# Will this change to a Trainium2 kernel pass its check?

The kernel runs 3 model parts in a row (pythia, phi, minicpm) on the 8 cores of one Trainium2 chip. It is written with Tile and Bass and kept as a source tree under src/, which a build step joins into one file. The check builds it, runs it in the instruction-level simulator with the race detector on, and compares the outputs with a reference. The source before the change passes.

## The change

~~~diff
--- a/src/minicpm/loads.py
+++ b/src/minicpm/loads.py
@@ -2,7 +2,7 @@
 from src.common.stream import Load
 from src.common.transpose import as_row, load_columns
 from src.common.weights import Sliced, model_slices
-from src.minicpm.config import BL, C, KT_F, ROW_COS, ROW_GC, ROW_SIN, WD_CUTS, WD_EARLY, WQ_CUTS
+from src.minicpm.config import C, KT_F, ROW_COS, ROW_GC, ROW_SIN, WD_CUTS, WD_EARLY, WQ_CUTS
 FLIGHT = 4
 def load_small(k):
     load_columns(k, k.gat, "g_a")
@@ -32,11 +32,7 @@
     w_kv = Load(k.wkv, (k.wkv[:], model_slices(k.ins["w_kv"], 0, 20)))
     k.stream.run("front", [w_q[0], w_uk, w_kv, *w_q[1:]])
 def load_cache(k):
-    k.lat = [*k.lat_first]
-    k.stream.run("cache", [_rot(k, 0), _latents(k, 0), _latents(k, 1), _rot(k, 1), _latents(k, 2)])
-def load_last_latents(k):
-    k.lat.append(k.lat_last)
-    k.stream.run("latents", [_latents(k, BL - 1)])
+    k.stream.run("cache", [_rot(k, 0), _latents(k, 0), _latents(k, 1), _rot(k, 1), *(_latents(k, i) for i in (2, 3))])
 def load_absorbed(k, after):
     w_uv = k.ins["w_uv"].rearrange("(p k) h e -> p (k h e)", p=P)
     w_o = k.ins["w_o"].rearrange("(j q c) n -> q j (c n)", j=4, c=5)
--- a/src/minicpm/plan.py
+++ b/src/minicpm/plan.py
@@ -13,7 +13,7 @@
     gate_up=5, squares=7, turned_hid=(0, 1, 3, 4), shares=(2, 7, 0), out=6,
 )
 IDLE = dict(
-    latents=(0, 1), queries=(4, 2), received=(2, 1), keys_2a=(6, 1), keys_2b=(4, 1),
+    latents=(0, 0), queries=(4, 1), received=(2, 1), keys_2a=(6, 1), keys_2b=(4, 1),
     keys_3a=(6, 1), tail=(3, 1), context=(2, 1), before_fetch=(5, 4), mix=(2, 8), w_o=(1, 1), x2=(0, 8),
     activation=(2, 4),
     hid=(2, 1), shares=(0, 6),
@@ -27,12 +27,11 @@
     live("phi.out", "mix", xs=[B, NL])
     live("phi.v", "query", wq=[[P, (b - a) * 480 + 32] for a, b in WQ_CUTS.cuts], gat=[P, 1, KD], wkv=[P, KD, KV])
     live("phi.v", "head", wuk=[P, 2, HL * HE], rows=[1, ROW_END])
-    live("phi.v", "keys", rot=[[P, 32, ROT]] * 2)
+    live("phi.down", "keys", rot=[[P, 32, ROT]] * 2)
     live("phi.out", "mix", wuv=[P, 2, H, HE])
     live("phi.out", "mix", wo=[P, 4, 5, NL])
     live("keys", "ffn", wg=WG_CUTS.tiles(FL, 2))
-    live("phi.v", "attention", lat_first=[[P, ST, C]] * (BL - 1))
-    live("phi.down", "attention", lat_last=[P, ST, C])
+    live("phi.down", "attention", lat=[[P, ST, C]] * BL)
     live("phi.down", "query", wukt=[HE, HL, 2, P], rope=[P, ROT], sel4=[B, BL])
     live("phi.down", "query", F32, cs=[P, 2], nsin=[P, 1], m7=[B, 2])
     live("phi.down", "keys", sel=[B, BL, 64])
--- a/src/phi/config.py
+++ b/src/phi/config.py
@@ -5,7 +5,8 @@
 NT = T // P
 ROT = 16
 GROUP = 4
-DOWN_EARLY = 8
+DOWN_EARLY = 6
 WUP_CUTS = Cuts((*((t, t + 1) for t in range(4)), *((t, t + 2) for t in range(4, KD, 2))))
 WQKV_CUTS = Cuts((t, t + 4) for t in range(0, KD, 4))
+QK_EARLY = 2
 
--- a/src/phi/loads.py
+++ b/src/phi/loads.py
@@ -2,18 +2,25 @@
 from src.common.heads import JT, bias_load, wo_loads
 from src.common.stream import Load
 from src.common.transpose import load_columns
-from src.phi.config import NT
+from src.common.weights import Sliced, model_slices
+from src.phi.config import NT, WQKV_CUTS
 def load_up(k):
     k.stream.run("phi_up", [*k.wup.loads(k.ins["w_up"]), bias_load(k)])
     load_columns(k, k.columns, "g_a", "b_a")
+def _qk(k, tiles, first):
+    weights = [k.ins["w_q"], k.ins["w_k"]]
+    cuts = WQKV_CUTS.cuts[first : first + len(tiles)]
+    return [Load(t, *((t[:, m], model_slices(w, *cut)) for m, w in enumerate(weights))) for t, cut in zip(tiles, cuts)]
+def load_qk_early(k):
+    k.stream.run("phi_qk", _qk(k, k.wqk_early, 0))
 def load_qkv(k, after):
+    k.wqk = Sliced(WQKV_CUTS, [*k.wqk_early, *k.wqk_late])
     angles = lambda name: k.ins[name][:, :].rearrange("(t p) c -> p t c", t=NT)
-    loads = k.wqk.loads(k.ins["w_q"], k.ins["w_k"])
-    loads.insert(2, Load(
+    small = Load(
         [k.cos, k.sin, k.bup], (k.cos[:], angles("cos")), (k.sin[:], angles("sin")),
         (k.bup[:], k.ins["b_up"][:].rearrange("(m j) -> m j", j=JT)),
-    ))
-    k.stream.run("phi_qkv", loads + k.wv.loads(k.ins["w_v"]), after)
+    )
+    k.stream.run("phi_qkv", [small, *_qk(k, k.wqk_late, len(k.wqk_early)), *k.wv.loads(k.ins["w_v"])], after)
 def _down(k, tiles, first):
     src = k.ins["w_down"][:, :].rearrange("(m j) n -> m j n", m=P)
     return [Load(t, (t[:], src[:, j, :])) for j, t in enumerate(tiles, first)]
--- a/src/phi/plan.py
+++ b/src/phi/plan.py
@@ -2,15 +2,15 @@
 from src.common.base import D, F32, KD, N_CORES, NL, P
 from src.common.heads import E, FL, HL, JT, NQ
 from src.common.norms import STATS
-from src.phi.config import DOWN_EARLY, GROUP, ROT, T, NT, WQKV_CUTS, WUP_CUTS
+from src.phi.config import DOWN_EARLY, GROUP, ROT, T, NT, QK_EARLY, WQKV_CUTS, WUP_CUTS
 def plan():
     live = Lives("phi")
     live.banks(spread=[3], up=[6, 7, 1, 5, 0, 4])
     live.banks(qk=[2, 6], v=[5, 0], turned_heads=[1, 4], scores=[2, 4, 6, 7], probs=[2, 6], values=[7, 2], mix=[6, 7])
     live.banks(chunk=[3, 1, 4, 5, 0, 6, 7, 6, 6])
-    live("pythia.down", "head", columns=[P, 2, KD])
-    live("pythia.down", "up", wup=WUP_CUTS.tiles(FL), bout=[P, 2, NL])
-    live("pythia.down", "v", bqkv=[P, 3, NL])
+    live("pythia.up", "head", columns=[P, 2, KD])
+    live("pythia.up", "up", wup=WUP_CUTS.tiles(FL), bout=[P, 2, NL])
+    live("pythia.up", "v", bqkv=[P, 3, NL])
     live("pythia.down", "qk", xg=[[P, KD, P + 2], [P, KD, P]])
     live("pythia.down", "up", F32, gbf=[P, KD, 2])
     live("pythia.down", "up", F32, stats=[P, N_CORES * NT * STATS])
@@ -19,7 +19,9 @@
     live("up", "qk", F32, copies=2, shifts=[P, GROUP, T])
     live("head", "up", s16=[[P, 2, NT]] * 2)
     live("head", "up", bup=[P, JT])
-    live("head", "qk", wqk=WQKV_CUTS.tiles(NQ, 2))
+    qk = [[P, 2, b - a, NQ] for a, b in WQKV_CUTS.cuts]
+    live("pythia.down", "v", wqk_early=qk[:QK_EARLY])
+    live("head", "v", wqk_late=qk[QK_EARLY:])
     live("head", "v", wv=WQKV_CUTS.tiles(NQ), cos=[P, NT, ROT], sin=[P, NT, ROT])
     live("up", "v", hT=[P, KD, T])
     live("up", "minicpm.query", wdown_first=[[P, D]] * DOWN_EARLY)
--- a/src/phi/weave.py
+++ b/src/phi/weave.py
@@ -77,8 +77,9 @@
     down_last(k, JT - 2)
 def out(k, following, prepare):
     k.part.append(k.part_last)
-    down_rest(k, 0)
+    down_rest(k, 0, 1)
+    arrival = finish_first(k, following)
     prepare()
-    down_rest(k, *range(1, CHUNKS - 1))
-    return finish_first(k, following)
+    down_rest(k, *range(2, CHUNKS - 1))
+    return arrival
 
--- a/src/pythia/down.py
+++ b/src/pythia/down.py
@@ -17,7 +17,7 @@
     )
 def down_freeing(k):
     i, acc = NT - 1, chunk_banks(k, CHUNKS)
-    features_first(k, acc, _hid(k, i), k.arena.by_claim(("pythia.wdown_first",), "phi.wqk", "phi.wv"))
+    features_first(k, acc, _hid(k, i), k.arena.by_claim(("pythia.wdown_first",), "phi.wqk_late", "phi.wv"))
     done = [*k.wdown[DOWN_FREED:], *k.wo, k.mixT, k.mixR, *k.hid[DOWN_FREED:]]
     last, owner = range(DOWN_FREED, JT), lambda rank: owns_rest(rank, i)
     chunks_last(k, "down3", acc, k.part[i], i, _hid(k, i), last, "a" * CHUNKS, owner, filled=done)
@@ -33,7 +33,7 @@
     for i in handed:
         scatter(k, f"sum{i}", k.recv[i], k.part[i])
     for i in handed:
-        sum_up(k, i, k.bsum[:], k.xres[i][:])
+        sum_up(k, i, k.bsum[:], k.xres[i][:], places=in_place(k.recv[i]))
         scale_twice(k, k.scaled[i], k.y[i], k.gain)
         k.dve.bn_stats(out=k.stats[:, i, :], in_=k.y[i][:])
         collect(k, i)
--- a/src/pythia/plan.py
+++ b/src/pythia/plan.py
@@ -39,6 +39,5 @@
     live("down", "sums", xres_first=[[P, NL]] * 2)
     live("down", "phi.down", y_handed=[[P, NL]] * 2)
     live("phi.up", "minicpm.keys", y_stored=[[P, NL]] * 2)
-    live("down", "sums", F32, four=[P, 4, NL], two=[P, 2, NL], one=[P, NL])
     return live
 
--- a/src/schedule.py
+++ b/src/schedule.py
@@ -23,9 +23,10 @@
     stage("pythia.head", pythia_head.head, pythia)
     stage("pythia.pass_two", pythia_weave.pass_two, pythia)
     stage("pythia.attend", pythia_weave.attend, pythia)
-    stage("pythia.up", pythia_up.up, pythia)
+    stage("pythia.up", phi_loads.load_up, phi)
+    pythia_up.up(pythia)
     stage("pythia.down", pythia_loads.load_residual, pythia, phi)
-    phi_loads.load_up(phi)
+    phi_loads.load_qk_early(phi)
     handed = len(phi.xg)
     pythia_down.down(pythia, range(0, 3))
     with block(pythia, pythia_down.traffic(pythia, phi), alternate=True):
@@ -44,10 +45,9 @@
         phi_weave.qk(phi)
         stage("phi.v", minicpm_loads.load_small, minicpm)
         minicpm_loads.load_front(minicpm)
-        minicpm_loads.load_cache(minicpm)
+        phi_weave.v(phi)
+        stage("phi.down", minicpm_loads.load_cache, minicpm)
         phi.stream.flush(late=True)
-        phi_weave.v(phi)
-        stage("phi.down", minicpm_loads.load_last_latents, minicpm)
         phi_weave.down(phi, lambda: minicpm_weave.begin(minicpm))
         settled = phi.exchange.settle()
         stage("phi.out", minicpm_loads.load_absorbed, minicpm, settled)
~~~

## Review

Nothing is printed yet beyond the diff. The hunks in src/phi/plan.py move tiles to pythia.up and split wqk, and src/phi/config.py shrinks DOWN_EARLY, which the plan uses, so the plan is the start. Which lifetimes and bank lists does the plan give to the phi tiles, and which of them end or start at the stages that the change shifts?

~~~text
$ cat -n src/phi/plan.py | sed -n '1,60p'
1	from src.common.arena import Lives
2	from src.common.base import D, F32, KD, N_CORES, NL, P
3	from src.common.heads import E, FL, HL, JT, NQ
4	from src.common.norms import STATS
5	from src.phi.config import DOWN_EARLY, GROUP, ROT, T, NT, WQKV_CUTS, WUP_CUTS
6	def plan():
7	    live = Lives("phi")
8	    live.banks(spread=[3], up=[6, 7, 1, 5, 0, 4])
9	    live.banks(qk=[2, 6], v=[5, 0], turned_heads=[1, 4], scores=[2, 4, 6, 7], probs=[2, 6], values=[7, 2], mix=[6, 7])
10	    live.banks(chunk=[3, 1, 4, 5, 0, 6, 7, 6, 6])
11	    live("pythia.down", "head", columns=[P, 2, KD])
12	    live("pythia.down", "up", wup=WUP_CUTS.tiles(FL), bout=[P, 2, NL])
13	    live("pythia.down", "v", bqkv=[P, 3, NL])
14	    live("pythia.down", "qk", xg=[[P, KD, P + 2], [P, KD, P]])
15	    live("pythia.down", "up", F32, gbf=[P, KD, 2])
16	    live("pythia.down", "up", F32, stats=[P, N_CORES * NT * STATS])
17	    live("head", "up", F32, mv=[P, NT, 2], s32=[P, 2, NT])
18	    live("up", "qk", F32, scaled=[P, GROUP, T])
19	    live("up", "qk", F32, copies=2, shifts=[P, GROUP, T])
20	    live("head", "up", s16=[[P, 2, NT]] * 2)
21	    live("head", "up", bup=[P, JT])
22	    live("head", "qk", wqk=WQKV_CUTS.tiles(NQ, 2))
23	    live("head", "v", wv=WQKV_CUTS.tiles(NQ), cos=[P, NT, ROT], sin=[P, NT, ROT])
24	    live("up", "v", hT=[P, KD, T])
25	    live("up", "minicpm.query", wdown_first=[[P, D]] * DOWN_EARLY)
26	    live("qk", "minicpm.query", wdown_last=[[P, D]] * (JT - DOWN_EARLY))
27	    live("up", "down", F32, spread=[P, 2, T], saved=[P, JT, NT, P + 2], up_bias=[P, JT], bupf=[P, JT], bsum=[P, NL])
28	    live("up", "v", F32, cos2=[P, NT, 2 * ROT], sin2=[P, NT, 2 * ROT])
29	    live("qk", "v", F32, neg=[P, NT, HL])
30	    live("qk", "v", F32, full=[P, 2, NQ], rot_a=[P, 2, HL, 2 * ROT], rot_b=[P, 2, HL, 2 * ROT])
31	    live("qk", "v", qk=[P, NT, 2 * HL, E], qkT=[E, 2 * HL, T])
32	    live("qk", "down", p=[[P, HL, (tt + 1) * P] for tt in range(NT)])
33	    live("qk", "down", F32, sums=[P, NT, HL])
34	    live("v", "down", mix=[P, NT, 3 * P])
35	    live("qk", "minicpm.query", hid=[P, JT, T], mixR=[P, T])
36	    live("qk", "minicpm.head", recv_first=[P, N_CORES, NL])
37	    live("qk", "minicpm.mix", recv_last=[P, N_CORES, NL])
38	    live("v", "down", v=[P, NT, NQ])
39	    live("qk", "minicpm.query", wo=[[P, D]] * 3)
40	    live("down", "down", pT=[[P, HL, tt + 1, P] for tt in range(NT)])
41	    live("down", "down", F32, rinv=[P, NT, HL])
42	    live("down", "minicpm.query", mixT=[P, 2, T])
43	    live("down", "out", part_first=[P, N_CORES, NL])
44	    live("out", "minicpm.mix", part_last=[P, N_CORES, NL])
45	    live("down", "minicpm.head", F32, rest_first=[P, NL])
46	    live("down", "minicpm.mix", F32, rest_last=[P, NL])
47	    live("out", "minicpm.head", four=[P, 4, NL])
48	    live("out", "minicpm.ffn", y=[[P, NL]] * NT)
49	    live("out", "minicpm.head", F32, two=[P, 2, NL], one=[P, NL])
50	    return live
~~~

Lines 11 to 50 of the plan give every phi lifetime; line 10 gives nine chunk banks with bank 6 three times, and lines 43 to 49 hold part, four, two, one and y for out. The weave hunk moves finish_first and splits down_rest. Where are these, in_place, sum_up, by_claim and chunk_banks defined, and who calls them?

~~~text
$ grep -rnE 'finish_first|down_rest|chunk_banks|in_place|sum_up|by_claim|\.four\b|\.two\b|\.one\b|places' src
src/pythia/down.py:5:from src.common.partials import chunk_banks, chunk_pipeline, in_place, scatter, sum_up
src/pythia/down.py:19:    i, acc = NT - 1, chunk_banks(k, CHUNKS)
src/pythia/down.py:20:    features_first(k, acc, _hid(k, i), k.arena.by_claim(("pythia.wdown_first",), "phi.wqk", "phi.wv"))
src/pythia/down.py:36:        sum_up(k, i, k.bsum[:], k.xres[i][:])
src/pythia/down.py:59:        sum_up(k, i, k.bsum[:], k.xres[i][:], places=in_place(k.recv[i]))
src/common/partials.py:6:def chunk_banks(k, count):
src/common/partials.py:11:    tiles, steps = chunk_banks(k, depth), []
src/common/partials.py:22:def in_place(recv):
src/common/partials.py:25:def sum_up(k, i, *terms, places=None):
src/common/partials.py:26:    recv, (four, two, one) = k.recv[i], places or (k.four[:], k.two[:], k.one[:])
src/common/transpose.py:27:    places = [rows[j : j + 1, :] if len(rows.shape) == 2 else rows[:, j, :] for j in range(len(names))]
src/common/transpose.py:28:    pieces = [(place, as_row(k.ins[name])) for place, name in zip(places, names)]
src/common/arena.py:129:    def by_claim(self, names, *later):
src/common/weights.py:22:            places = [tile[:, m] for m in range(len(weights))] if len(tile.shape) == 4 else [tile[:]]
src/common/weights.py:23:            pieces = [(place, model_slices(weight, *cut)) for place, weight in zip(places, weights)]
src/common/heads.py:23:    places = [k.bqkv[:, j] for j in range(3)] + [k.bout[:, j] for j in range(2)]
src/common/heads.py:25:    return Load([k.bqkv, k.bout], *zip(places, rows))
src/phi/down.py:6:from src.common.partials import chunk_banks, chunk_pipeline, evacuate, in_place, scatter, sum_up
src/phi/down.py:21:def down_rest(k, *chunks):
src/phi/down.py:26:    c, bank = CHUNKS - 1, chunk_banks(k, 1)[0]
src/phi/down.py:35:def finish_first(k, following):
src/phi/down.py:36:    sum_up(k, 0, k.rest_first[:])
src/phi/down.py:43:    sum_up(k, 1, k.rest_last[:], places=in_place(k.recv[1]))
src/phi/weave.py:3:from src.common.partials import chunk_banks
src/phi/weave.py:7:from src.phi.down import down_first, down_last, down_rest, finish_first, residual
src/phi/weave.py:59:    k.acc0, k.part = chunk_banks(k, CHUNKS), [k.part_first]
src/phi/weave.py:80:    down_rest(k, 0)
src/phi/weave.py:82:    down_rest(k, *range(1, CHUNKS - 1))
src/phi/weave.py:83:    return finish_first(k, following)
~~~

The list places down_rest and finish_first in src/phi/down.py:21 and :35, called from src/phi/weave.py:80-83, and sum_up in src/common/partials.py:25. Open hazards so far: PSUM bank reuse in down_rest, SBUF overlaps, in_place aliasing, queue order. What do down_first, down_rest and finish_first issue, and on which chunks?

~~~text
$ cat -n src/phi/down.py | sed -n '1,60p'
1	from src.common.base import ALU, CHUNKS, P
2	from src.common.exchange import Traffic
3	from src.common.handover import collect, hand_over, landings
4	from src.common.heads import JT, chunks_last, features_first, output_products, output_steps
5	from src.common.matmul import Woven
6	from src.common.partials import chunk_banks, chunk_pipeline, evacuate, in_place, scatter, sum_up
7	from src.common.transpose import copy
8	from src.phi.config import NT
9	def traffic(k, following):
10	    k.recv = [k.recv_first, k.recv_last]
11	    slots = ("sum0", "sum1", "x", "out0", "out1")
12	    return Traffic(slots, [*k.recv, *landings(k, range(NT)), following.x])
13	def _hid(k, tt):
14	    return lambda j: k.hid[:, j, tt * P : (tt + 1) * P]
15	def down_first(k, j0, j1, chunks=range(CHUNKS)):
16	    features_first(k, k.acc0, _hid(k, 0), range(j0, j1), chunks, opens=j0 == 0)
17	def down_last(k, j0):
18	    done = [k.hid, k.mixT, k.mixR, *k.wo, *k.wdown[j0:]]
19	    chunks_last(k, "phi_down0", k.acc0, k.part[0], 0, _hid(k, 0), range(j0, JT), "vavav", filled=done)
20	    scatter(k, "sum0", k.recv[0], k.part[0])
21	def down_rest(k, *chunks):
22	    products = lambda n, ps: output_products(k, ps, 1, chunks[n], _hid(k, 1))
23	    parts, done = [(k.part[1], c) for c in chunks], [k.hid, k.mixT, k.mixR, *k.wo, *k.wdown]
24	    chunk_pipeline(k, f"phi_down{chunks[0] + 1}", min(2, len(chunks)), parts, products, filled=done)
25	def last_chunk(k):
26	    c, bank = CHUNKS - 1, chunk_banks(k, 1)[0]
27	    steps = output_steps(k, bank[:], 1, c, _hid(k, 1))
28	    return Woven(lambda step: step(), [(step,) for step in [*steps, lambda: evacuate(k, "a", k.part[1], c, bank)]])
29	def send_rest(k):
30	    scatter(k, "sum1", k.recv[1], k.part[1])
31	    collect(k, 0)
32	def residual(k):
33	    for x, rest in zip(k.xres, (k.rest_first, k.rest_last)):
34	        k.pool.tensor_tensor(out=rest[:], in0=x[:], in1=k.bsum[:], op=ALU.add)
35	def finish_first(k, following):
36	    sum_up(k, 0, k.rest_first[:])
37	    rows = k.y[0][0 : following.x.shape[0], :]
38	    arrival = hand_over(k, "x", following.x, rows)
39	    copy(k, "v", following.xs[:], rows)
40	    return arrival
41	def finish_rest(k):
42	    k.exchange.settle()
43	    sum_up(k, 1, k.rest_last[:], places=in_place(k.recv[1]))
44	    collect(k, 1)
~~~

down_rest at src/phi/down.py:24 asks for min(2, len(chunks)) banks, last_chunk at :26 asks for one more. With the new split the requests become two and two instead of one and two, against the nine-entry list of src/phi/plan.py:10. How does chunk_banks in src/common/partials.py take entries, and how do chunk_pipeline and sum_up order evacuation and reuse?

~~~text
$ cat -n src/common/partials.py | sed -n '1,50p'
1	from src.common.base import ALU, CHUNKS, CW, F32, N_CORES, P
2	from src.common.pipeline import Step, pipeline
3	from src.common.transpose import copy
4	def chunk(w, c):
5	    return w.rearrange("p (r c n) -> p c r n", r=N_CORES, c=CHUNKS)[:, c]
6	def chunk_banks(k, count):
7	    return [k.bank("chunk", [P, N_CORES, CW]) for _ in range(count)]
8	def evacuate(k, engine, part, c, ps):
9	    return copy(k, engine, part[:, :, c * CW : (c + 1) * CW], ps[:])
10	def chunk_pipeline(k, name, depth, chunks, products, **done):
11	    tiles, steps = chunk_banks(k, depth), []
12	    for n, (part, c) in enumerate(chunks):
13	        ps = tiles[n % depth]
14	        frees = [part] * all(part is not other for other, _ in chunks[n + 1 :])
15	        frees += [ps] * (n + depth >= len(chunks))
16	        empty = lambda part=part, c=c, ps=ps: evacuate(k, "a", part, c, ps)
17	        steps.append(Step(lambda n=n, ps=ps: products(n, ps[:]), [(k.act, empty)], frees))
18	    pipeline(k, name, steps, depth, **done)
19	def scatter(k, slot, recv, part):
20	    k.exchange.send(slot, (recv[:], part[:]), rearrange="R p S n -> S p R n")
21	    k.exchange.arrive(slot, recv)
22	def in_place(recv):
23	    pairs = recv[:, 4:8].rearrange("p c n -> p (c n)").bitcast(F32).rearrange("p (c n) -> p c n", c=2)
24	    return recv[:, 0:4], pairs, pairs[:, 0]
25	def sum_up(k, i, *terms, places=None):
26	    recv, (four, two, one) = k.recv[i], places or (k.four[:], k.two[:], k.one[:])
27	    add = lambda out, a, b: k.dve.tensor_tensor(out=out, in0=a, in1=b, op=ALU.add)
28	    k.exchange.arrivals_only(add(four, recv[:, 0:4], recv[:, 4:8]))
29	    add(two, four[:, 0:2], four[:, 2:4])
30	    add(one, two[:, 0], two[:, 1])
31	    for term in terms[:-1]:
32	        add(one, one, term)
33	    add(k.y[i][:], one, terms[-1])
~~~

The list placed by_claim in src/common/arena.py:129, and the plan calls live.banks for the chunk list. Besides the claims that the wqk_late name would resolve, this file likely holds the bank allocator. How does the arena hand out a bank by name, and what happens after the ninth entry of the chunk list?

~~~text
$ cat -n src/common/arena.py | sed -n '84,150p'
84	    for new in blocks:
85	        lowest = 0
86	        for start, end, s in placed:
87	            if s.first <= new.last and new.first <= s.last:
88	                if lowest + new.bytes <= start:
89	                    break
90	                lowest = max(lowest, end)
91	        at[new] = lowest
92	        insort(placed, (lowest, lowest + new.bytes, new), key=lambda p: p[0])
93	    return at
94	class Arena:
95	    def __init__(self, ctx, tc, stages, plans):
96	        self.stages, self.now, self.layers = stages, -1, {}
97	        self.tiles = {name: tiles for plan in plans for name, tiles in plan.tiles.items()}
98	        self.turns = {name: turn for plan in plans for name, turn in plan.turns.items()}
99	        limit = tc.nc.sbuf_bytes_remaining // ALIGN * ALIGN
100	        height = pack([s for specs, _ in self.tiles.values() for s in specs], stages, limit)
101	        assert height <= limit, f"the plan needs {height} of {limit} bytes"
102	        self.sbuf = ctx.enter_context(tc.tile_pool(name="sbuf", bufs=1))
103	        self.psum = ctx.enter_context(tc.tile_pool(name="psum", bufs=1, space=PSUM))
104	    def serve(self, layer, name):
105	        self.layers.setdefault(name, []).append(layer)
106	    def enter(self, stage):
107	        self.now += 1
108	        assert self.stages[self.now] == stage, f"{stage} where {self.stages[self.now]} is due"
109	        for name, (specs, wrap) in self.tiles.items():
110	            plan, attribute = name.split(".")
111	            if specs[0].copies > 1:
112	                continue
113	            if specs[0].last == self.now - 1:
114	                for layer in self.layers[plan]:
115	                    delattr(layer, attribute)
116	            if specs[0].first == self.now:
117	                tile = wrap([self.place(s) for s in specs])
118	                for layer in self.layers[plan]:
119	                    setattr(layer, attribute, tile)
120	    def close(self):
121	        assert self.now == len(self.stages) - 1, f"ends in {self.stages[self.now]}"
122	    def place(self, spec):
123	        assert spec.first <= self.now <= spec.last, f"{spec.name} in {self.stages[self.now]}"
124	        at = spec.at + spec.taken % spec.copies * spec.stride
125	        spec.taken += 1
126	        return self.sbuf.tile(spec.shape, spec.dtype, name=spec.name, offset=at)
127	    def fresh(self, name):
128	        return self.place(self.tiles[name][0][0])
129	    def by_claim(self, names, *later):
130	        ours, takers = ([s for name in group for s in self.tiles[name][0]] for group in (names, later))
131	        meets = lambda a, b: a.at < b.at + b.bytes and b.at < a.at + a.bytes
132	        first = [next((n for n, t in enumerate(takers) if meets(s, t)), len(takers)) for s in ours]
133	        return sorted(range(len(first)), key=first.__getitem__)
134	    def bank(self, name, shape, dtype):
135	        turn = self.turns[name]
136	        turn.append(turn.pop(0))
137	        return self.psum.tile(shape, dtype, name=f"{name.replace('.', '_')}_b{turn[-1]}", offset=turn[-1] * BANK_BYTES)
~~~

Arena.bank at src/common/arena.py:134-137 rotates the list; src/common/partials.py:11 takes all banks before any step. After five for acc0, the calls of two and two take 6,7 and then 6,6: two tiles in one bank together. How does src/common/pipeline.py order steps and release the frees list that partials.py:14-18 fills?

~~~text
$ grep -rnE . src/common/pipeline.py
1:class Step:
2:    def __init__(self, fill, empty, frees=()):
3:        self.fill, self.empty, self.frees = fill, empty, list(frees)
4:def pipeline(k, name, steps, depth, filled=(), emptied=()):
5:    full, free = k.pipes
6:    done, after = {}, []
7:    count = 0
8:    for step in steps:
9:        count += len(step.empty)
10:        after.append(count)
11:        done[free, count] = step.frees
12:    done[free, count] = [*done[free, count], *emptied]
13:    done[full, len(steps)] = list(filled)
14:    with k.tc.tile_critical(name=name, done=done):
15:        for n, step in enumerate(steps):
16:            if n >= depth:
17:                k.pe.wait_ge(free, after[n - depth])
18:            step.fill().then_inc(full, 1)
19:            for engine in dict.fromkeys(engine for engine, _ in step.empty):
20:                engine.wait_ge(full, n + 1)
21:            for _, evacuate in step.empty:
22:                evacuate().then_inc(free, 1)
~~~

In src/common/pipeline.py:14-22 the steps sit in one tile_critical; the PE waits on free only from step depth on, so with depth 2 the kernel gives the second fill no wait of its own for the first evacuation in bank 6. What does the library do about tile_critical, its done map, and overlapping allocations, a race or a cycle?

~~~text
$ grep -rnE 'tile_critical|deadlock|Deadlock|cycle|def tile\(|overlap|def release|done\b.*dict' lib/concourse
(library or docs, not printed)
~~~

The library list ran to 591 lines and did not reach the file that defines tile_critical; it names a pool-dependency stub with an alloc-after-release notion and a deadlock callback in the scheduler stub. What do the pages on Tile say about a critical section whose tiles lie at one offset, and when their slots are awaited?

~~~text
$ grep -rnE 'tile_critical|offset=|same offset' docs
(library or docs, not printed)
~~~

The list shows that docs/trainium-docs/programming-models/02-tile.md:48-61 treats tiles with offsets and lines 118-140 treat critical sections; it says that inside a section Tile adds no waits between instructions. Which instruction must wait when two overlapping tiles are both written inside one section: is that written as a cycle, an error or nothing?

~~~text
$ cat -n docs/trainium-docs/programming-models/02-tile.md | sed -n '46,66p'
(library or docs, not printed)
~~~

The page's offset section near line 48 is the rule for overlapping tiles; line 118 speaks of the body of a section, and line 140 opens a section with a done map. What does a done map order, and what orders a second in-section user of the same bytes when the kernel itself gives no wait?

~~~text
$ cat -n docs/trainium-docs/programming-models/02-tile.md | sed -n '116,176p'
(library or docs, not printed)
~~~

Lines 46-66 and 116-176 of 02-tile.md say a tile's first write waits for the last use of tiles written earlier on its bytes, and that an instruction reading one such tile and writing the other deadlocks the build; they leave two such tiles within one section open, while body order is the kernel's. What do the remaining rules say on that case?

~~~text
$ cat -n docs/trainium-docs/programming-models/02-tile.md | sed -n '177,204p'
(library or docs, not printed)
~~~

Lines 177-204 of 02-tile.md did not show a rule for two tiles on one bank inside one section; the page refers to concourse/tile.py for TileCollectiveContext. How does that file treat a critical section's tiles when slots are allocated and released: is the section scheduled as one unit, and does the deadlock report name such a case?

~~~text
$ grep -rnE '[Dd]eadlock|critical.*(slot|tile is|releas|alloc|one inst|as a whole|unit)|same bytes|share bytes|shares bytes' lib/concourse/tile.py
(library or docs, not printed)
~~~

The lines of lib/concourse/tile.py did not show how a section's slots are released or name this case. The pages do say that overlapping tiles wait for the earlier tile's last use, that an instruction reading one and writing the other deadlocks the build, and so does writing one inside a block, If or loop that also uses the other, written earlier outside. SBUF packing and the queue order stay open. Does the build refuse the two bank 6 tiles of one section?

## Verdict

1. The change moves loads and lifetimes, splits wqk, makes more pythia sums in place, and splits down_rest into (0, 1) and (2, 3), with finish_first between; five chunks are likely, from the five letters at src/phi/down.py:19.
2. Banks: src/common/arena.py:134-137 rotates the list of src/phi/plan.py:10, and src/common/partials.py:11 takes depth banks first. Before: acc0 took 3, 1, 4, 5, 0; down_rest(0) took 6; the next call 7, 6; last_chunk 6. Each section had distinct banks.
3. Now down_rest(0, 1) takes 6, 7 and down_rest(2, 3) takes 6, 6. Both tiles are written in one tile_critical (src/common/pipeline.py:14-22), where the PE waits on free only from n >= depth, so nothing in the body orders the second fill after the first evacuation.
4. By 02-tile.md:48 the second tile's first write waits for the first tile's last use, which lies in the same section. Lines 62-63 give a deadlock for like cases. A section scheduled as one unit likely waits on itself; a data race is the lesser chance.
5. in_place: partials.py:22-33 keeps the halves apart and adds elementwise; rounding is likely harmless. The name phi.wqk_late exists in the new plan.
6. Open: the SBUF height (arena.py:100-101) and the order of the moved loads and the x send; weighed lower.

Forecast: deadlock.

## The check

~~~text
tile_stack_pythia_phi_minicpm_b.py: 49 modules, 2456 lines
E   concourse.bass_interp.DeadlockException: Deadlock detected!
E   Tile minicpm_wd_early_0_7880 (needed by I-9810, InstRemoteWaitInc from src/common/stream.py:15) is waiting for a slot of tag 'offset=96704 bytes=5120 bufs=1 align_bytes=32' of pool 'sbuf' (bufs=1); live tiles on the bytes of that tag's free slots: phi_recv_first_0_6962.
E   Tile phi_chunk_b6_7810 (needed by I-9787, InstRemoteWaitInc from src/common/pipeline.py:14) is waiting for a slot of tag 'offset=12288 bytes=2048 bufs=1 align_bytes=32' of pool 'psum' (bufs=1); all of that tag's slots are held by phi_chunk_b6_7809.
E   If the tiles on a line above must be live at the same time, raise bufs= for their tag or give some of them another tag.
E   If tiles on the same bytes must be live at the same time, give one of them other bytes, for example with offset= or a larger ring window.
Core 0 deadlocked waiting for tile slot minicpm_wd_early_0_7880 (space=SB, bytes=655360, tag=Some("offset=96704 bytes=5120 bufs=1 align_bytes=32_sbuf_95")) in I-9810
Core 0 deadlocked waiting for tile slot phi_chunk_b6_7810 (space=PSUM, bytes=262144, tag=Some("offset=12288 bytes=2048 bufs=1 align_bytes=32_psum_98")) in I-9787
(cores stuck: [0]; every core's waits and its program are in check.log)
1 failed
~~~

## Finding the cause

The result shows the answer deadlock: phi_chunk_b6_7810 waits for the slot held by phi_chunk_b6_7809, as the bank count gives, and minicpm_wd_early_0 waits for bytes of phi_recv_first. Is the second wait a follow-up of the first? Which calls stand in src/schedule.py between phi.down and the minicpm stages, and where does the block that owns recv end?

~~~text
$ cat -n src/schedule.py | sed -n '24,84p'
24	    stage("pythia.pass_two", pythia_weave.pass_two, pythia)
25	    stage("pythia.attend", pythia_weave.attend, pythia)
26	    stage("pythia.up", phi_loads.load_up, phi)
27	    pythia_up.up(pythia)
28	    stage("pythia.down", pythia_loads.load_residual, pythia, phi)
29	    phi_loads.load_qk_early(phi)
30	    handed = len(phi.xg)
31	    pythia_down.down(pythia, range(0, 3))
32	    with block(pythia, pythia_down.traffic(pythia, phi), alternate=True):
33	        stage("pythia.sums", pythia_down.sums, pythia, phi)
34	        left = pythia_down.hand_on(pythia, phi)
35	        pythia_down.down_freeing(pythia)
36	        phi_norm.gains(phi)
37	        phi.xres = pythia.y
38	        pythia_down.last_sum(pythia)
39	        stage("phi.head", phi_weave.head, phi, left)
40	    stage("phi.up", phi_weave.up, phi, lambda: pythia_down.late_sums(pythia, handed))
41	    arena.enter("phi.qk")
42	    late = pythia_down.late_traffic(pythia, handed)
43	    with block(phi, phi_down.traffic(phi, minicpm), late, minicpm_queries.traffic(minicpm)):
44	        pythia_down.late_collects(pythia, handed)
45	        phi_weave.qk(phi)
46	        stage("phi.v", minicpm_loads.load_small, minicpm)
47	        minicpm_loads.load_front(minicpm)
48	        phi_weave.v(phi)
49	        stage("phi.down", minicpm_loads.load_cache, minicpm)
50	        phi.stream.flush(late=True)
51	        phi_weave.down(phi, lambda: minicpm_weave.begin(minicpm))
52	        settled = phi.exchange.settle()
53	        stage("phi.out", minicpm_loads.load_absorbed, minicpm, settled)
54	        prepare = lambda: minicpm_weave.prepare(minicpm)
55	        arrived = stage("minicpm.head", phi_weave.out, phi, minicpm, prepare)
56	        fill = phi_down.last_chunk(phi)
57	        minicpm_weave.head(minicpm, phi, fill)
58	        stage("minicpm.query", minicpm_loads.load_down_early, minicpm, arrived)
59	        minicpm_weave.query(minicpm, fill)
60	        phi_down.send_rest(phi)
61	        stage("minicpm.keys", minicpm_weave.keys, minicpm)
62	        stage("minicpm.attention", minicpm_weave.attention, minicpm)
63	        stage("minicpm.mix", minicpm_weave.mix, minicpm)
64	        minicpm_weave.mixed(minicpm)
65	        phi_down.finish_rest(phi)
66	        phi.stream.flush(late=True)
67	        stage("minicpm.ffn", minicpm_weave.ffn, minicpm)
~~~

Lines 43-58 show the block with phi traffic open over both waits, finish_first and down_rest within minicpm.head at line 55, and load_down_early after it at line 58; they do not show what holds phi_recv_first. Which instructions does the log list as the waiting ones around I-9787 and I-9810, and which still hold phi_recv_first?

~~~text
$ grep -rnE 'I-97[789][0-9]|I-98[01][0-9]|recv_first' check.log
3:Core 0, ins I-9788, InstRemoteWaitInc from src/common/pipeline.py:14 deadlocked waiting for instruction I-9787, InstRemoteWaitInc from src/common/pipeline.py:14 to start in instruction I-9788
4:Core 0, ins I-9789, InstRemoteWaitInc from src/common/pipeline.py:14 deadlocked waiting for instruction I-9788, InstRemoteWaitInc from src/common/pipeline.py:14 to start in instruction I-9789
5:Core 0, ins I-9790, InstRemoteWaitInc from src/common/pipeline.py:14 deadlocked waiting for instruction I-9789, InstRemoteWaitInc from src/common/pipeline.py:14 to start in instruction I-9790
6:Core 0, ins I-9791, InstRemoteWaitInc from src/common/pipeline.py:14 deadlocked waiting for instruction I-9790, InstRemoteWaitInc from src/common/pipeline.py:14 to start in instruction I-9791
7:Core 0, ins I-9792, InstRemoteWaitInc from src/common/pipeline.py:14 deadlocked waiting for instruction I-9791, InstRemoteWaitInc from src/common/pipeline.py:14 to start in instruction I-9792
8:Core 0, ins I-9793, InstRemoteWaitInc from src/common/pipeline.py:14 deadlocked waiting for instruction I-9792, InstRemoteWaitInc from src/common/pipeline.py:14 to start in instruction I-9793
9:Core 0, ins I-9794, InstRemoteWaitInc from src/common/pipeline.py:14 deadlocked waiting for instruction I-9793, InstRemoteWaitInc from src/common/pipeline.py:14 to start in instruction I-9794
10:Core 0, ins I-9795, InstRemoteWaitInc from src/common/pipeline.py:14 deadlocked waiting for instruction I-9794, InstRemoteWaitInc from src/common/pipeline.py:14 to start in instruction I-9795
11:Core 0, ins I-9796, InstRemoteWaitInc from src/common/pipeline.py:14 deadlocked waiting for instruction I-9795, InstRemoteWaitInc from src/common/pipeline.py:14 to start in instruction I-9796
12:Core 0, ins I-9797, InstRemoteWaitInc from src/common/pipeline.py:14 deadlocked waiting for instruction I-9796, InstRemoteWaitInc from src/common/pipeline.py:14 to start in instruction I-9797
13:Core 0, ins I-9798, InstRemoteWaitInc from src/common/pipeline.py:14 deadlocked waiting for instruction I-9797, InstRemoteWaitInc from src/common/pipeline.py:14 to start in instruction I-9798
14:Core 0, ins I-9799, InstRemoteWaitInc from src/common/pipeline.py:14 deadlocked waiting for instruction I-9798, InstRemoteWaitInc from src/common/pipeline.py:14 to start in instruction I-9799
15:Core 0, ins I-9800, InstRemoteWaitInc from src/common/pipeline.py:14 deadlocked waiting for instruction I-9799, InstRemoteWaitInc from src/common/pipeline.py:14 to start in instruction I-9800
16:Core 0, ins I-9801, InstRemoteWaitInc from src/common/pipeline.py:14 deadlocked waiting for instruction I-9800, InstRemoteWaitInc from src/common/pipeline.py:14 to start in instruction I-9801
17:Core 0, ins I-9802, InstRemoteWaitInc from src/common/pipeline.py:14 deadlocked waiting for instruction I-9801, InstRemoteWaitInc from src/common/pipeline.py:14 to start in instruction I-9802
[cut]
~~~

Those lines show section I-7812 of pipeline.py:14 blocked because I-9787 inside it cannot start; they did not show what holds phi_recv_first. Which waits lie between ordinary instructions or on a slot, outside the bodies of the sections, and does one of them name a user of phi_recv_first that stands behind I-7812?

~~~text
$ grep -rnE 'ins I-[0-8][0-9]{3},.*waiting for (instruction I-[0-8][0-9]{3}|[^i])|release|tile slot|live tiles' check.log
54:Core 0, ins I-7843, InstRemoteWaitInc from src/common/pipeline.py:14 deadlocked waiting for instruction I-7812, BassTileCriticalSection from src/common/pipeline.py:14 to start in instruction I-7843
56:Core 0, ins I-7844, InstRemoteWaitInc from src/common/pipeline.py:14 deadlocked waiting for instruction I-7843, InstRemoteWaitInc from src/common/pipeline.py:14 to start in instruction I-7844
57:Core 0, ins I-7844, InstRemoteWaitInc from src/common/pipeline.py:14 deadlocked waiting for instruction I-7812, BassTileCriticalSection from src/common/pipeline.py:14 to start in instruction I-7844
58:Core 0, ins I-7845, InstRemoteWaitInc from src/common/pipeline.py:14 deadlocked waiting for instruction I-7844, InstRemoteWaitInc from src/common/pipeline.py:14 to start in instruction I-7845
59:Core 0, ins I-7845, InstRemoteWaitInc from src/common/pipeline.py:14 deadlocked waiting for instruction I-7812, BassTileCriticalSection from src/common/pipeline.py:14 to start in instruction I-7845
69:Core 0, ins I-7848, InstMatmult from src/common/transpose.py:12 deadlocked waiting for instruction I-7847, InstMatmult from src/common/transpose.py:12 to start in instruction I-7848
70:Core 0, ins I-7849, InstMatmult from src/common/transpose.py:12 deadlocked waiting for instruction I-7848, InstMatmult from src/common/transpose.py:12 to start in instruction I-7849
71:Core 0, ins I-7849, InstMatmult from src/common/transpose.py:12 deadlocked waiting for instruction I-7847, InstMatmult from src/common/transpose.py:12 to start in instruction I-7849
72:Core 0, ins I-7850, InstMatmult from src/common/transpose.py:12 deadlocked waiting for instruction I-7847, InstMatmult from src/common/transpose.py:12 to start in instruction I-7850
73:Core 0, ins I-7850, InstMatmult from src/common/transpose.py:12 deadlocked waiting for instruction I-7849, InstMatmult from src/common/transpose.py:12 to start in instruction I-7850
74:Core 0, ins I-7850, InstMatmult from src/common/transpose.py:12 deadlocked waiting for instruction I-7848, InstMatmult from src/common/transpose.py:12 to start in instruction I-7850
75:Core 0, ins I-7851, InstMatmult from src/common/transpose.py:12 deadlocked waiting for instruction I-7847, InstMatmult from src/common/transpose.py:12 to start in instruction I-7851
76:Core 0, ins I-7851, InstMatmult from src/common/transpose.py:12 deadlocked waiting for instruction I-7849, InstMatmult from src/common/transpose.py:12 to start in instruction I-7851
77:Core 0, ins I-7851, InstMatmult from src/common/transpose.py:12 deadlocked waiting for instruction I-7848, InstMatmult from src/common/transpose.py:12 to start in instruction I-7851
78:Core 0, ins I-7851, InstMatmult from src/common/transpose.py:12 deadlocked waiting for instruction I-7850, InstMatmult from src/common/transpose.py:12 to start in instruction I-7851
[cut]
~~~

The list shows later PE matmuls behind I-7812; it did not show the holder of phi_recv_first. Which waiting lines start in the stream, exchange, handover or partials files, and does the sum of recv_first stand among the stuck instructions, or is it an instruction of the exchange?

~~~text
$ grep -rnE 'ins I-[0-9]+, [A-Za-z]+ from src/(common/(stream|exchange|handover|partials)|phi|minicpm|schedule)[a-z/]*\.py:[0-9]+ deadlocked' check.log
114:Core 0, ins I-7857, InstTensorTensor from src/minicpm/queries.py:19 deadlocked waiting for instruction I-7852, InstMatmult from src/common/transpose.py:12 to complete in instruction I-7857
115:Core 0, ins I-7857, InstTensorTensor from src/minicpm/queries.py:19 deadlocked waiting for instruction I-7856, InstMatmult from src/common/transpose.py:12 to complete in instruction I-7857
116:Core 0, ins I-7857, InstTensorTensor from src/minicpm/queries.py:19 deadlocked waiting for instruction I-7849, InstMatmult from src/common/transpose.py:12 to complete in instruction I-7857
117:Core 0, ins I-7857, InstTensorTensor from src/minicpm/queries.py:19 deadlocked waiting for instruction I-7853, InstMatmult from src/common/transpose.py:12 to complete in instruction I-7857
118:Core 0, ins I-7857, InstTensorTensor from src/minicpm/queries.py:19 deadlocked waiting for instruction I-7850, InstMatmult from src/common/transpose.py:12 to complete in instruction I-7857
119:Core 0, ins I-7857, InstTensorTensor from src/minicpm/queries.py:19 deadlocked waiting for instruction I-7854, InstMatmult from src/common/transpose.py:12 to complete in instruction I-7857
120:Core 0, ins I-7857, InstTensorTensor from src/minicpm/queries.py:19 deadlocked waiting for instruction I-7847, InstMatmult from src/common/transpose.py:12 to complete in instruction I-7857
121:Core 0, ins I-7857, InstTensorTensor from src/minicpm/queries.py:19 deadlocked waiting for instruction I-7851, InstMatmult from src/common/transpose.py:12 to complete in instruction I-7857
122:Core 0, ins I-7857, InstTensorTensor from src/minicpm/queries.py:19 deadlocked waiting for instruction I-7855, InstMatmult from src/common/transpose.py:12 to complete in instruction I-7857
123:Core 0, ins I-7857, InstTensorTensor from src/minicpm/queries.py:19 deadlocked waiting for instruction I-7848, InstMatmult from src/common/transpose.py:12 to complete in instruction I-7857
170:Core 0, ins I-7868, InstTensorTensor from src/minicpm/queries.py:19 deadlocked waiting for instruction I-7863, InstMatmult from src/common/transpose.py:12 to complete in instruction I-7868
171:Core 0, ins I-7868, InstTensorTensor from src/minicpm/queries.py:19 deadlocked waiting for instruction I-7867, InstMatmult from src/common/transpose.py:12 to complete in instruction I-7868
172:Core 0, ins I-7868, InstTensorTensor from src/minicpm/queries.py:19 deadlocked waiting for instruction I-7860, InstMatmult from src/common/transpose.py:12 to complete in instruction I-7868
173:Core 0, ins I-7868, InstTensorTensor from src/minicpm/queries.py:19 deadlocked waiting for instruction I-7864, InstMatmult from src/common/transpose.py:12 to complete in instruction I-7868
174:Core 0, ins I-7868, InstTensorTensor from src/minicpm/queries.py:19 deadlocked waiting for instruction I-7861, InstMatmult from src/common/transpose.py:12 to complete in instruction I-7868
[cut]
~~~

The list shows the stream section I-7884 of wd_early stuck behind I-9810; I-9813 also waits for I-9806 of pipeline.py:14. It did not show the holder of phi_recv_first. How does src/common/exchange.py take and release a recv tile: at the sum, at settle, or at the end of the block?

~~~text
$ grep -rnE . src/common/exchange.py
1:from contextlib import contextmanager
2:from concourse import bass
3:from src.common.base import ENG, GROUPS, N_CORES
4:from src.common.order import no_wait
5:from src.common.routes import arms
6:class Traffic:
7:    def __init__(self, slots, buffers):
8:        self.slots, self.buffers = list(slots), [b[:] for b in buffers]
9:@contextmanager
10:def block(k, *traffic, alternate=False):
11:    slots = [slot for t in traffic for slot in t.slots]
12:    assert len(set(slots)) == len(slots), slots
13:    with k.tc.collective(
14:        replica_groups=GROUPS, shared_outs=[b for t in traffic for b in t.buffers], sems=len(slots) + 1,
15:        alternate_barrier_sems=alternate,
16:    ) as cc:
17:        k.exchange.open(cc, slots)
18:        yield
19:        k.exchange.close()
20:class Exchange:
21:    def __init__(self, tc):
22:        self.tc, self.nc, self.cc = tc, tc.nc, None
23:    def open(self, cc, slots):
24:        assert self.cc is None
25:        self.cc, self.slots, self.sent = cc, dict(zip(slots, cc.sems)), cc.sems[-1]
26:        self.due, self.triggers, self.sources = {}, [], []
27:    def close(self):
28:        assert not self.due, f"nobody waits for {list(self.due)}"
29:        if self.sources:
30:            self.settle()
31:        self.cc = None
32:    def settle(self):
33:        inc = len(self.sources) * self.nc.gpsimd.remote_dma_broadcast_local_sem_inc
34:        wait = self.cc.wait_inc(self.sent, inc, acquire_for_writing=self.sources, block_collective=True)
35:        self.sources = []
36:        return wait
37:    def send(self, slot, *parts, tracked=False, **word):
38:        local = None if tracked else self.sent
39:        for out, in_ in parts:
40:            inc = self.cc.remote_dma_broadcast_einops(
(70 lines in all)
~~~

The shown lines of src/common/exchange.py:10-18 pass every recv tile of a traffic as shared_outs of one collective; they did not show a release at the sum. Where does the plan place wd_early and the minicpm banks, and which minicpm tiles or banks meet the stages of down_rest(2, 3), so that a longer phi bank list adds no second wait?

~~~text
$ grep -rnE 'banks\(|wd_early|wd_late|lives?\(.*(head|query)' src/minicpm/plan.py
23:    live.banks(ps=(1, 5, 0, 4, 2, 3, 6, 7))
28:    live("phi.v", "query", wq=[[P, (b - a) * 480 + 32] for a, b in WQ_CUTS.cuts], gat=[P, 1, KD], wkv=[P, KD, KV])
29:    live("phi.v", "head", wuk=[P, 2, HL * HE], rows=[1, ROW_END])
35:    live("phi.down", "query", wukt=[HE, HL, 2, P], rope=[P, ROT], sel4=[B, BL])
36:    live("phi.down", "query", F32, cs=[P, 2], nsin=[P, 1], m7=[B, 2])
41:    live("head", "query", xt=[P, KD, B])
42:    live("head", "query", F32, ssum=[B, 1], ra=[B, 1], rab=[B, HQ])
43:    live("query", "query", qt=[HQ, HL * B])
44:    live("query", "keys", qsend=[B, HL * ROW], kvsend=[B, KV])
45:    live("query", "query", F32, rat=[HQ, B])
50:    live("query", "attention", rott=[P, BL * 4, P])
60:    live("mix", "ffn", wdr=[REM, D], wd_late=[[P, 1, D]] * (KT_F - WD_EARLY))
61:    live("query", "ffn", wd_early=[[P, 1, D]] * WD_EARLY)
~~~

The plan places wd_early from query to ffn at src/minicpm/plan.py:61 and phi_recv_first to minicpm.head in the phi plan, so their lifetimes follow each other; no line named the holder, and the second wait is likely a consequence of the stuck section. Does a tenth bank entry, which returns 6 to last_chunk, cure both waits?

The message names phi_chunk_b6_7810 waiting for the bank 6 slot that phi_chunk_b6_7809 holds. The weave hunk turned down_rest(0) and down_rest(1, 2, 3) into down_rest(0, 1) and down_rest(2, 3). src/common/partials.py:11 takes min(2, chunks) banks per call, so the requests after acc0's five rose from 1 + 2 + 1 to 2 + 2 + 1, ten in all, while the list of src/phi/plan.py:10 kept nine. The calls took 6, 7 and then 6, 6. Both tiles of the second call are written in one section, I-7812 (pipeline.py:14); the report has the second wait for the slot that the first holds. The wait of minicpm_wd_early_0 on phi_recv_first is likely a follow-up.

~~~diff
--- a/src/phi/plan.py
+++ b/src/phi/plan.py
@@ -7,7 +7,7 @@
     live = Lives("phi")
     live.banks(spread=[3], up=[6, 7, 1, 5, 0, 4])
     live.banks(qk=[2, 6], v=[5, 0], turned_heads=[1, 4], scores=[2, 4, 6, 7], probs=[2, 6], values=[7, 2], mix=[6, 7])
-    live.banks(chunk=[3, 1, 4, 5, 0, 6, 7, 6, 6])
+    live.banks(chunk=[3, 1, 4, 5, 0, 6, 7, 6, 7, 6])
     live("pythia.up", "head", columns=[P, 2, KD])
     live("pythia.up", "up", wup=WUP_CUTS.tiles(FL), bout=[P, 2, NL])
     live("pythia.up", "v", bqkv=[P, 3, NL])
~~~

The build likely gets past the slot wait, since down_rest(2, 3) then takes 6 and 7 and last_chunk takes 6 as before the change. The check likely passes; what remains uncertain is whether the wait of minicpm_wd_early_0 on phi_recv_first was only a follow-up.

~~~text
tile_stack_pythia_phi_minicpm_b.py: 49 modules, 2456 lines
Relative error of output 0 in the simulator: 4.097e-03
Relative error of output 1 in the simulator: 5.977e-03
Relative error of output 2 in the simulator: 7.595e-03
1 passed
~~~

## Why

The weave hunk regroups down_rest from (0) and (1, 2, 3) into (0, 1) and (2, 3). Since src/phi/down.py:24 asks for min(2, len(chunks)) banks per call, phi's chunk requests rise from nine to ten, while the rotating list at src/phi/plan.py:10 still had nine entries. The second call therefore received bank 6 twice. Both tiles are used in one tile_critical (src/common/pipeline.py:14), and Tile's scheduler stopped the build: phi_chunk_b6_7810 waited for the slot held by phi_chunk_b6_7809. With one entry, 7, added, the check passed. The reported wait of minicpm_wd_early_0 on phi_recv_first went with the same edit; the runs do not show what held that tile. In these runs, a two-bank down_rest call given one bank twice failed at the build, and two-bank down_rest calls given two different banks held.

Read before the verdict: src/phi/plan.py:1-60, src/phi/down.py:1-60, src/common/partials.py:1-50, src/common/arena.py:84-150, docs/trainium-docs/programming-models/02-tile.md:46-66, docs/trainium-docs/programming-models/02-tile.md:116-176, docs/trainium-docs/programming-models/02-tile.md:177-204.
